# Will this change to a Trainium2 kernel pass its check?

The kernel runs 3 model parts in a row (vith, minicpm2, bitnet) on the 8 cores of one Trainium2 chip. It is written with Tile and Bass and kept as a source tree under src/, which a build step joins into one file. The check builds it, runs it in the instruction-level simulator with the race detector on, and compares the outputs with a reference. The source before the change passes.

## The change

~~~diff
--- a/src/common/norm.py
+++ b/src/common/norm.py
@@ -2,7 +2,7 @@
 from src.common.section import wait
 BANK, STAT_BANK = 2, 7
 WIDE = 12 * 32
-_LIVES = (("v0", "start", "v_mlp"), ("v1", "start", "v_mlp"), ("ma", "v_mlp", "m_ab"), ("mb", "v_mlp", "b_mlp"), ("mc", "m_ab", "b_attn"), ("b", "m_c", "end"))
+_LIVES = (("v0", "start", "v_mlp"), ("v1", "start", "v_mlp"), ("ma", "v_mlp", "m_ab"), ("mb", "v_mlp", "b_attn"), ("mc", "m_ab", "b_mlp"), ("b", "m_c", "end"))
 ENTRIES = [
     (f"nm_{kind}_{name}", (128, size), dtype, first, last)
     for name, first, last in _LIVES
--- a/src/minicpm2/mlp.py
+++ b/src/minicpm2/mlp.py
@@ -38,11 +38,11 @@
     k.dve.mark(k.nc.vector.memset(k.sb["m_wo2"][64:128, :], 0.0))
     k.finish(dve=["m_wdown", "m_wo2"])
     yield
-def down(k, part, every=None):
+def down(k, part, every=None, banks=BANKS):
     sb, n = k.sb, part.name
     yield from partial.project(
         k, part, sb[f"m_part{n}"][:], range(TILES),
         lambda s, m: sb["m_wdown"][:, s, m * 128 : (m + 1) * 128], lambda s: sb[f"m_hid{n}"][:, s, :],
-        HID_TILES, BANKS, ["m_wdown", f"m_hid{n}"], every,
+        HID_TILES, banks, ["m_wdown", f"m_hid{n}"], every,
     )
 
--- a/src/minicpm2/oproj.py
+++ b/src/minicpm2/oproj.py
@@ -1,13 +1,13 @@
 from src.common import exchange, partial
 from src.minicpm2.config import TILES
 BANKS = (0, 1)
-def run(k, part):
+def run(k, part, banks=BANKS):
     sb, n = k.sb, part.name
     w, mix = (sb["m_wo01"], sb["m_wo2"]), (sb[f"m_mix01{n}"], sb[f"m_mix2{n}"])
     yield from partial.project(
         k, part, sb[f"m_part{n}"][:], range(TILES),
         lambda s, m: w[s][:, m * 128 : (m + 1) * 128], lambda s: mix[s][:],
-        2, BANKS, ["m_wo01", "m_wo2", f"m_mix01{n}", f"m_mix2{n}"],
+        2, banks, ["m_wo01", "m_wo2", f"m_mix01{n}", f"m_mix2{n}"],
     )
 def share(k, part):
     exchange.swap(k, k.sb[f"m_rs{part.name}"][:], k.sb[f"m_part{part.name}"][:])
--- a/src/minicpm2/plan.py
+++ b/src/minicpm2/plan.py
@@ -23,13 +23,13 @@
     ("m_t1", (128, 2, 256), F32, "m_ab", "m_c"),
     ("m_t2", (128, 2, 256), F32, "m_ab", "m_c"),
     ("m_vt", (DIM, TOKENS), BF16, "m_ab", "m_c"),
-    ("m_q01", (128, TOKENS), BF16, "m_ab", "b_attn"),
-    ("m_kq", (128, TOKENS), BF16, "m_ab", "b_attn"),
-    ("m_k2", (128, TOKENS), BF16, "m_ab", "b_attn"),
-    ("m_v", (128, 5, DIM), BF16, "m_ab", "b_attn"),
-    ("m_p", (128, 3, TOKENS), BF16, "v_qkv", "b_attn"),
-    ("m_stat", (128, 6, 4), F32, "m_ab", "b_attn"),
-    ("m_rowsall", (20, CORES, WIDTH), BF16, "tail", "end"),
+    ("m_q01", (128, TOKENS), BF16, "m_ab", "b_oproj"),
+    ("m_kq", (128, TOKENS), BF16, "m_ab", "b_oproj"),
+    ("m_k2", (128, TOKENS), BF16, "m_ab", "b_oproj"),
+    ("m_v", (128, 5, DIM), BF16, "m_ab", "b_oproj"),
+    ("m_p", (128, 3, TOKENS), BF16, "v_qkv", "b_oproj"),
+    ("m_stat", (128, 6, 4), F32, "m_ab", "b_oproj"),
+    ("m_rowsall", (32, CORES, WIDTH), BF16, "tail", "end"),
     ("m_rowsa", (12, WIDTH), BF16, "m_c", "end"),
     ("rows0", (32, WIDTH), BF16, "m_ab", "end"),
     ("rows1", (32, WIDTH), BF16, "m_ab", "end"),
@@ -37,8 +37,8 @@
 ]
 _LIVES = {
     "a": (("m_ab", "m_ab"), "m_ab", ("m_ab", "m_ab"), "m_c"),
-    "b": (("m_c", "b_attn"), "b_mlp", ("tail", "tail"), "tail"),
-    "c": (("m_ab", "m_ab"), "m_c", ("b_oproj", "b_mlp"), "tail"),
+    "b": (("m_ab", "m_ab"), "m_c", ("b_oproj", "b_mlp"), "b_mlp"),
+    "c": (("m_c", "b_oproj"), "b_oproj", ("b_mlp", "tail"), "tail"),
 }
 for _p in THIRDS:
     _n, _w = _p.name, _p.width
@@ -51,7 +51,7 @@
         (f"m_mix01{_n}", (128, _p.count), BF16, _attn[0], _oproj),
         (f"m_mix2{_n}", (128, _p.count), BF16, _attn[0], _oproj),
         (f"m_part{_n}", (128, CORES, TILES * _w), BF16, _oproj, _out),
-        (f"m_rs{_n}", (128, CORES, TILES * _w), BF16, {"a": "v_mlp", "b": "b_attn", "c": "m_ab"}[_n], _out),
+        (f"m_rs{_n}", (128, CORES, TILES * _w), BF16, {"a": "v_mlp", "b": "m_ab", "c": "b_attn"}[_n], _out),
         (f"m_hid{_n}", (128, HID_TILES, _p.count), BF16, *_mlp),
         (f"m_y{_n}", (128, TILES, _w), BF16, _out, "end"),
     ]
--- a/src/schedule.py
+++ b/src/schedule.py
@@ -64,65 +64,68 @@
     m_oproj.share(k, A)
     weave(k, "m_firstc", _v1_to_m(k), (stream.beside(2), 0, 1), (m_norms.keep_input(k, B), 3, 1))
     m_norms.share(k, C)
+    weave(k, "m_attnb0", m_attention.run(k, B, (0,)), (warm(k, 0, 4, 2), 0, 1))
     weave(k, "m_norm2a", m_norms.second(k, A), (m_norms.keep_input(k, C), 2, 1))
     m_norms.share(k, A)
-    weave(k, "m_qkvc", m_qkv.run(k, C), (v_output.turn(k, V0, (6, 7)), 0, 1), (stream.beside(6), 0, 1))
+    weave(k, "m_attnb1", m_attention.run(k, B, (1,)), (v_output.turn(k, V0, (1, 2)), 0, 1), (warm(k, 0, 4, 3), 0, 1))
     v_output.store(k, V0)
-    weave(k, "m_gatea", m_mlp.gate_up(k, A, every=12, lag=1), (m_attention.run(k, C, (0,)), 0, 1))
-    weave(k, "m_downa", m_mlp.down(k, A), (m_attention.run(k, C, (1,)), 0, 1))
+    weave(k, "m_gatea", m_mlp.gate_up(k, A, every=12, lag=1), (m_attention.run(k, B, (2,)), 0, 1), (stream.beside(6), 0, 1))
+    weave(k, "m_downa", m_mlp.down(k, A))
     m_oproj.share(k, A)
-    weave(k, "m_attnc2", m_attention.run(k, C, (2,)), (v_output.turn(k, V1, (0, 1)), 0, 1))
-    v_output.store(k, V1)
+    weave(k, "m_qkvc", m_qkv.run(k, C), (v_output.turn(k, V1, (6, 7)), 0, 1))
     k.stage = "m_c"
     weave(k, "b_first", _a_to_bitnet(k))
     b_norms.share(k)
-    weave(k, "m_oprojc", m_oproj.run(k, C))
-    m_oproj.share(k, C)
-    weave(k, "m_attnb0", m_attention.run(k, B, (0, 1)), (m_output.turn(k, A, (0, 1)), 3, 1))
+    weave(k, "m_oprojb", m_oproj.run(k, B, banks=(0, 1, 3, 4)))
+    m_oproj.share(k, B)
+    v_output.store(k, V1)
+    weave(k, "m_attnc0", m_attention.run(k, C, (0,)), (m_output.turn(k, A, (1, 2)), 0, 1), (warm(k, 0, 4, 3), 0, 1))
 def _a_to_bitnet(k):
     yield from m_output.finish(k, A)
     yield from b_norms.first(k, k.dve.count)
 def _bitnet(k, stream):
     k.stage = "b_attn"
-    weave(k, "b_qkv", b_qkv.run(k))
+    weave(k, "b_qkv", b_qkv.run(k), (b_norms.keep_input(k), 0, 1))
     b_qkv.share(k)
-    weave(k, "m_norm2c", m_norms.second(k, C), (b_norms.keep_input(k), 1, 1))
-    m_norms.share(k, C)
     b_norms.slices(k)
+    weave(k, "m_attnc1", m_attention.run(k, C, (1,)), (stream.beside(5), 0, 1), (warm(k, 0, 4, 2), 0, 1))
     m_output.store(k, A)
-    weave(k, "m_attnb2", m_attention.run(k, B, (2,)), (stream.beside(5), 0, 1))
-    weave(k, "b_rope", b_rope.run(k), (warm(k, 3, 3, 2), 0, 1))
-    weave(k, "b_scores", b_scores.run(k), (warm(k, 3, 3, 2), 0, 1))
+    weave(k, "b_rope", b_rope.run(k), (warm(k, 3, 2, 2), 0, 1))
+    weave(k, "m_norm2b", m_norms.second(k, B))
+    m_norms.share(k, B)
+    weave(k, "b_scores", b_scores.run(k), (warm(k, 3, 2, 2), 0, 1))
     weave(k, "b_mix", b_mix.run(k))
     b_mix.share(k)
     k.stage = "b_oproj"
-    weave(k, "m_gatec0", m_mlp.gate_up(k, C, 0, 2, every=12), (stream.beside(4), 0, 1))
+    weave(k, "m_attnc2", m_attention.run(k, C, (2,)), (m_mlp.gate_up(k, B, 0, 2, every=12), 0, 1), (stream.beside(4), 0, 1))
     weave(k, "b_oproj", b_oproj.run(k))
     b_oproj.share(k)
-    weave(k, "m_gatec1", m_mlp.gate_up(k, C, 2, 4, every=12), (stream.beside(4), 0, 1))
+    weave(k, "m_oprojc", m_oproj.run(k, C, banks=(0, 1, 4, 5)), (stream.beside(4), 0, 1))
+    m_oproj.share(k, C)
+    weave(k, "m_gateb1", m_mlp.gate_up(k, B, 2, 4, every=12), (stream.beside(2), 0, 1))
     k.stage = "b_mlp"
-    weave(k, "b_norm2", b_norms.second(k), (m_oproj.run(k, B), 0, 1))
+    weave(k, "b_norm2", b_norms.second(k), (m_mlp.down(k, B, every=4), 0, 2))
     b_norms.share(k)
     m_oproj.share(k, B)
-    weave(k, "m_downc", m_mlp.down(k, C), (stream.beside(2), 0, 1))
-    m_oproj.share(k, C)
-    weave(k, "b_gate", b_mlp.gate(k), (m_norms.second(k, B), 1, 1), (stream.beside(4), 0, 1))
-    m_norms.share(k, B)
-    weave(k, "b_up", b_mlp.up(k), (stream.beside(4), 0, 1))
+    weave(k, "m_norm2c", m_norms.second(k, C))
+    m_norms.share(k, C)
+    weave(k, "b_gate", b_mlp.gate(k), (stream.beside(4), 0, 1))
+    weave(k, "b_up", b_mlp.up(k), (m_output.finish(k, B), 1, 1), (stream.beside(4), 0, 1))
     b_mlp.share(k)
     v_output.to_dram(k)
     m_output.to_dram(k, A)
+    weave(k, "m_gatec0", m_mlp.gate_up(k, C, 0, 2, every=12), (m_output.turn(k, B, (6, 7)), 0, 1))
+    m_output.store(k, B)
     k.stage = "tail"
-    weave(k, "m_gateb", m_mlp.gate_up(k, B, every=12), (m_output.finish(k, C), 1, 1))
-    weave(k, "m_downb", m_mlp.down(k, B), (m_output.turn(k, C, (6, 7)), 0, 1))
-    m_oproj.share(k, B)
-    m_output.store(k, C)
+    weave(k, "m_gatec1", m_mlp.gate_up(k, C, 2, 4, every=12))
     weave(k, "b_down", b_down.run(k))
     b_down.store(k)
-    m_output.to_dram(k, C)
-    weave(k, "m_finb", m_output.finish(k, B))
-    weave(k, "m_rowsb", m_output.turn(k, B, (6, 7)))
-    m_output.store_last(k, B)
+    weave(k, "m_downc", m_mlp.down(k, C, banks=(0, 1, 3, 4)))
+    m_oproj.share(k, C)
+    m_output.to_dram(k, B)
+    weave(k, "m_finc", m_output.finish(k, C))
+    weave(k, "m_rowsc", m_output.turn(k, C, (6, 7)))
+    m_output.store_last(k, C)
 def run(k, stream):
     k.stage = "start"
     _start(k, stream)
~~~

## Review

The diff reorders the calls in src/schedule.py, changes the lives of thirds B and C in src/minicpm2/plan.py, and passes new PSUM banks to project. Which calls stand unchanged around the hunk, which stages does the schedule set, and what is still running when m_attnb0 starts?

~~~text
$ cat -n src/schedule.py | sed -n '1,80p'
1	from src.bitnet import cache as b_cache, down as b_down, mix as b_mix, mlp as b_mlp, norms as b_norms, oproj as b_oproj, qkv as b_qkv, rope as b_rope, scores as b_scores, tables as b_tables
2	from src.common import consts, vectors
3	from src.common.matmul import warm
4	from src.common.parts import A, B, C, V0, V1
5	from src.common.section import weave
6	from src.minicpm2 import attention as m_attention, mlp as m_mlp, norms as m_norms, oproj as m_oproj, output as m_output, qkv as m_qkv, tables as m_tables
7	from src.vith import attention as v_attention, embed, mlp as v_mlp, norms as v_norms, oproj as v_oproj, output as v_output, qkv as v_qkv
8	STAGES = ["start", "v_qkv", "v_attn", "v_mlp", "m_ab", "m_c", "b_attn", "b_oproj", "b_mlp", "tail", "end"]
9	def _start(k, stream):
10	    embed.load(k)
11	    embed.load_vectors(k)
12	    weave(k, "vectors_clear", vectors.clear(k))
13	    consts.build(k)
14	    stream.now(3)
15	    vectors.load(k)
16	    weave(k, "embed", embed.turn(k))
17	    for half in (V0, V1):
18	        weave(k, f"v_first{half.name}", v_norms.first(k, half))
19	        v_norms.share(k, half)
20	    m_tables.load(k, k.nc.sync)
21	    b_tables.load(k, k.nc.sync)
22	    m_tables.build(k)
23	    weave(k, "vectors", vectors.turn(k, 3))
24	    for half in (V0, V1):
25	        weave(k, f"v_bias{half.name}", v_norms.add_bias(k, half, "vith_b_o"))
26	    weave(k, "warm_start", warm(k, 3, 1, 8))
27	def _vith(k, stream):
28	    k.stage = "v_qkv"
29	    weave(k, "v_qkv0", v_qkv.run(k, V0), (stream.beside(6), 0, 1))
30	    weave(k, "v_qkv1", v_qkv.run(k, V1), (stream.beside(6), 0, 1))
31	    weave(k, "m_tables", m_tables.turn(k))
32	    weave(k, "b_tables", b_tables.build(k))
33	    k.stage = "v_attn"
34	    weave(k, "v_attn0", v_attention.run(k, V0), (stream.beside(6), 0, 1), (warm(k, 0, 6, 3), 0, 1))
35	    weave(k, "v_oproj0", v_oproj.run(k, V0))
36	    v_oproj.share(k, V0)
37	    weave(k, "v_attn1", v_attention.run(k, V1), (stream.beside(2), 0, 1), (warm(k, 0, 6, 3), 0, 1))
38	    weave(k, "v_norm0", v_norms.second(k, V0), (v_oproj.run(k, V1), 0, 1))
39	    v_norms.share(k, V0)
40	    v_oproj.share(k, V1)
41	    weave(k, "b_keys", b_cache.turns(k, [(lo, min(60, lo + 8), 3 + i % 5, i % 2 == 0) for i, lo in enumerate(range(0, 60, 8))]), (m_mlp.clear(k), 4, 1))
42	    k.stage = "v_mlp"
43	    weave(k, "v_up0", v_norms.second(k, V1), (v_mlp.up(k, V0, banks=(0, 1, 3, 4), lag=3), 0, 1), (stream.beside(6), 0, 1))
44	    v_norms.share(k, V1)
45	    weave(k, "v_down0", v_mlp.down(k, V0), (stream.beside(3), 0, 1))
46	    v_oproj.share(k, V0)
47	    weave(k, "v_up1", v_mlp.up(k, V1), (stream.beside(4), 0, 1))
48	    weave(k, "v_down1", v_mlp.down(k, V1, every=5), (_v0_to_m(k), 0, 1), (stream.beside(2), 0, 1))
49	    m_norms.share(k, A)
50	    m_norms.share(k, B)
51	    v_oproj.share(k, V1)
52	def _v0_to_m(k):
53	    yield from v_output.finish(k, V0)
54	    for part in (A, B):
55	        yield from m_norms.first(k, part, k.dve.count)
56	def _v1_to_m(k):
57	    yield from v_output.finish(k, V1)
58	    yield from m_norms.first(k, C, k.dve.count)
59	def _minicpm2(k, stream):
60	    k.stage = "m_ab"
61	    weave(k, "m_qkva", warm(k, 3, 1, 8), (m_qkv.run(k, A), 0, 1), (m_norms.keep_input(k, A), 0, 1))
62	    weave(k, "m_attna", m_attention.run(k, A), (m_qkv.run(k, B), 0, 1), (stream.beside(5), 0, 1))
63	    weave(k, "m_oproja", m_oproj.run(k, A))
64	    m_oproj.share(k, A)
65	    weave(k, "m_firstc", _v1_to_m(k), (stream.beside(2), 0, 1), (m_norms.keep_input(k, B), 3, 1))
66	    m_norms.share(k, C)
67	    weave(k, "m_norm2a", m_norms.second(k, A), (m_norms.keep_input(k, C), 2, 1))
68	    m_norms.share(k, A)
69	    weave(k, "m_qkvc", m_qkv.run(k, C), (v_output.turn(k, V0, (6, 7)), 0, 1), (stream.beside(6), 0, 1))
70	    v_output.store(k, V0)
71	    weave(k, "m_gatea", m_mlp.gate_up(k, A, every=12, lag=1), (m_attention.run(k, C, (0,)), 0, 1))
72	    weave(k, "m_downa", m_mlp.down(k, A), (m_attention.run(k, C, (1,)), 0, 1))
73	    m_oproj.share(k, A)
74	    weave(k, "m_attnc2", m_attention.run(k, C, (2,)), (v_output.turn(k, V1, (0, 1)), 0, 1))
75	    v_output.store(k, V1)
76	    k.stage = "m_c"
77	    weave(k, "b_first", _a_to_bitnet(k))
78	    b_norms.share(k)
79	    weave(k, "m_oprojc", m_oproj.run(k, C))
80	    m_oproj.share(k, C)
~~~

Lines 59-80 are the order before the change; the diff shows that attention of B now runs beside warm, v_output.turn with banks (1, 2) and gate_up of A. Hazards so far: shared PSUM banks, live ranges in the arena, exchange counts. Which banks, tiles, waits and marks does src/minicpm2/attention.py use for those calls?

~~~text
$ cat -n src/minicpm2/attention.py | sed -n '1,80p'
1	from src.common import attention
2	from src.common.section import wait
3	from src.minicpm2.config import DIM, HEADS, PART_TILES, TILE_SIZES, TILE_STARTS
4	def _operands(sb, j):
5	    if j == 0:
6	        return sb["m_q01"][0:64, :], sb["m_kq"][0:64, :]
7	    return (sb["m_q01"] if j == 1 else sb["m_kq"])[64:128, :], sb["m_k2"][64:128, :]
8	def _score(k, j, at, rows):
9	    sb, pe, end = k.sb, k.nc.tensor, at + rows
10	    q, key = _operands(sb, j)
11	    def go(ps):
12	        pe.matmul(ps, lhsT=q[:, at:end], rhs=key[:, 0:end], start=True, stop=False)
13	        return pe.matmul(ps[:, at:end], lhsT=sb["ident"][0:rows, 0:rows], rhs=sb["causal"][0:rows, 0:rows], start=False, stop=True)
14	    return go
15	def _mix(k, part, j):
16	    sb, nc, n = k.sb, k.nc, part.name
17	    row = 64 if j == 1 else 0
18	    def go(bank):
19	        ps = k.bank(bank, DIM, part.count, row0=row)
20	        last = PART_TILES[n][-1]
21	        for c in range(last + 1):
22	            rows, lo = TILE_SIZES[c], max(0, TILE_STARTS[c] - part.first)
23	            mm = nc.tensor.matmul(ps[:, lo:], lhsT=sb["m_v"][0:rows, c, :], rhs=sb[f"m_pt{n}"][0:rows, j, c, lo:], start=c == 0, stop=c == last)
24	        wait(nc.vector, k.pe, k.pe.mark(mm))
25	        return k.dve, k.dve.mark(nc.vector.tensor_copy(sb[f"m_mix{2 if j == 2 else '01'}{n}"][row : row + DIM, :], ps))
26	    return go
27	def run(k, part, heads=range(HEADS)):
28	    sb, n = k.sb, part.name
29	    units, mixes = [], {}
30	    for j in heads:
31	        for i in PART_TILES[n]:
32	            at, rows = TILE_STARTS[i], TILE_SIZES[i]
33	            store = sb[f"m_pt{n}"][:, j, 0 : i + 1, at - part.first : at - part.first + rows]
34	            units.append(attention.Unit(rows, at + rows, _score(k, j, at, rows), TILE_STARTS[0 : i + 1], store))
35	        mixes[len(units) - 1] = _mix(k, part, j)
36	    if 2 in heads:
37	        k.dve.mark(k.nc.vector.memset(sb[f"m_mix2{n}"][64:128, :], 0.0))
38	    yield from attention.run(k, units, sb["m_p"], sb["m_stat"], mixes, by_act=lambda u: u % 2 == 0)
39	    banks, names = attention.banks(units), [f"m_pt{n}", "m_p", "m_stat"]
40	    k.finish(
41	        pe=[*banks, *names, *(["m_q01"] if set(heads) - {2} else []), *(["m_kq"] if set(heads) - {1} else []), *(["m_k2"] if set(heads) - {0} else []), "m_v", "ident", "causal"],
42	        act=[*banks, *names],
43	        dve=[*banks, *names, *[f"m_mix{m}{n}" for m in ("01", "2") if set(heads) & ({0, 1} if m == "01" else {2})]],
44	    )
45	    yield
~~~

Lines 17-45 showed per-head units, a _mix that copies on the vector engine, and a finish list containing attention.banks(units). The banks themselves were not shown. Which banks does src/common/attention.py take for scores, transposes and mixes, and in which engine order?

~~~text
$ cat -n src/common/attention.py | sed -n '1,80p'
1	from src.common.hw import ALU, FN, X
2	from src.common.section import wait
3	S_BANKS, T_BANKS = (3, 4, 5), (6, 7)
4	RING = 3
5	def banks(units):
6	    return (*S_BANKS[: len(units)], *T_BANKS[: len(units)])
7	class Unit:
8	    def __init__(self, rows, keys, score, starts, store):
9	        self.rows, self.keys, self.score, self.starts, self.store = rows, keys, score, starts, store
10	def run(k, units, p_ring, stat, mixes, by_act):
11	    pe, dve, act = k.nc.tensor, k.nc.vector, k.nc.scalar
12	    n = len(units)
13	    scored, peaked, exped, normed, turned, stored = ({} for _ in range(6))
14	    free = {}
15	    ident = k.sb["ident"]
16	    def score(u):
17	        unit = units[u]
18	        if u - 3 in exped:
19	            wait(pe, k.act, exped[u - 3])
20	        scored[u] = k.pe.mark(unit.score(k.bank(S_BANKS[u % 3], unit.rows, unit.keys)))
21	    def peak(u):
22	        unit, st = units[u], stat[0 : units[u].rows, u, :]
23	        ps = k.bank(S_BANKS[u % 3], unit.rows, unit.keys)
24	        wait(dve, k.pe, scored[u])
25	        peaked[u] = k.dve.mark(dve.reduce_max(st[:, 0:1], ps, axis=X, negate=True))
26	        wait(act, k.dve, peaked[u])
27	        if u - RING in turned:
28	            wait(act, k.pe, turned[u - RING])
29	        p = p_ring[0 : unit.rows, u % RING, 0 : unit.keys]
30	        exped[u] = k.act.mark(act.activation(p, ps, FN.Exp, bias=st[:, 0:1], accum_out=st[:, 1:2]))
31	    def turn(u):
32	        unit, st = units[u], stat[0 : units[u].rows, u, :]
33	        p = p_ring[0 : unit.rows, u % RING, :]
34	        wait(dve, k.act, exped[u])
35	        wait(dve, k.dve, k.dve.mark(dve.reciprocal(st[:, 2:3], st[:, 1:2])))
36	        normed[u] = k.dve.mark(dve.tensor_scalar(p[:, 0 : unit.keys], p[:, 0 : unit.keys], st[:, 2:3], None, op0=ALU.mult))
37	        if u % 2 in free:
38	            wait(pe, *free[u % 2])
39	        wait(pe, k.dve, normed[u])
40	        ps = k.bank16(T_BANKS[u % 2], 128, len(unit.starts) * unit.rows)
41	        for c, at in enumerate(unit.starts):
42	            tr = pe.transpose(ps[:, c * unit.rows : (c + 1) * unit.rows], p[:, at : at + 128], ident[0 : unit.rows, 0 : unit.rows])
43	        turned[u] = k.pe.mark(tr)
44	    def store(u):
45	        unit = units[u]
46	        src = k.bank16(T_BANKS[u % 2], 128, len(unit.starts) * unit.rows).rearrange("p (c n) -> p c n", n=unit.rows)
47	        line, engine, copy = (k.act, act, act.copy) if by_act(u) else (k.dve, dve, dve.tensor_copy)
48	        wait(engine, k.pe, turned[u])
49	        stored[u] = free[u % 2] = (line, line.mark(copy(unit.store, src)))
50	    def mix(u):
51	        for v in range(max(0, u - 1), u + 1):
52	            wait(pe, *stored[v])
53	        free[u % 2] = mixes[u](T_BANKS[u % 2])
54	    score(0)
55	    for step in range(n + 2):
56	        if step + 1 < n:
57	            score(step + 1)
58	        if step < n:
59	            peak(step)
60	        yield
61	        if 0 <= step - 1 < n:
62	            turn(step - 1)
63	        if 0 <= step - 2 < n:
64	            store(step - 2)
65	            if step - 2 in mixes:
66	                mix(step - 2)
~~~

Lines 3-10 gave scores banks 3, 4, 5 and mixes 6 and 7, cut to the number of units; lines 38 and 55-66 order units within one run only. What does the section module do across weaves: who waits for finish lists of banks and tiles, and how does weave interleave?

~~~text
$ cat -n src/common/section.py | sed -n '1,80p'
1	from contextlib import contextmanager
2	SETS = 3
3	class Line:
4	    def __init__(self, tc, name):
5	        self.sem, self.count = tc.alloc_semaphore(name), 0
6	    def mark(self, inst):
7	        inst.then_inc(self.sem, 1)
8	        self.count += 1
9	        return self.count
10	def wait(engine, line, count):
11	    if count:
12	        engine.wait_ge(line.sem, count)
13	class Lines:
14	    def __init__(self, tc):
15	        self.sets = [{n: Line(tc, f"{n}{i}") for n in ("pe", "act", "dve", "pool")} for i in range(SETS)]
16	        self.turn = 0
17	    def next(self):
18	        self.turn += 1
19	        lines = self.sets[self.turn % SETS]
20	        for line in lines.values():
21	            line.count = 0
22	        return lines
23	@contextmanager
24	def section(k, name):
25	    lines = k.lines.next()
26	    k.pe, k.act, k.dve, k.pool = (lines[n] for n in ("pe", "act", "dve", "pool"))
27	    k.done = {}
28	    with k.tc.tile_critical(name=name, done=k.done):
29	        yield
30	        for line in lines.values():
31	            if line.count:
32	                k.done.setdefault((line.sem, line.count), [])
33	def weave(k, name, main, *others):
34	    with section(k, name):
35	        for i, _ in enumerate(main):
36	            for stage, first, every in others:
37	                if i >= first and (i - first) % every == 0:
38	                    next(stage, None)
39	        for stage, _, _ in others:
40	            for _ in stage:
41	                pass
~~~

Lines 23-41 run every woven stage inside one tile_critical section on one of three semaphore sets. Which banks does each stage in the changed weaves take, and where are finish, bank, beside and warm defined?

~~~text
$ grep -rnE 'BANKS?\b.*=|BANKS?\b.*in|def (finish|bank|bank16|beside|warm|turn|project|swap|share|second|first|keep_input|gate_up|down|alloc|tile_critical|place|store|store_last|to_dram)\b|k\.bank(16)?\(' src
src/minicpm2/output.py:5:def finish(k, part):
src/minicpm2/output.py:7:    yield from residual.add(k, k.sb[f"m_x{n}"][:], k.sb[f"m_rs{n}"][:], norm.BANK, scale=DAMP, copy16=k.sb[f"m_y{n}"][:], keep=False)
src/minicpm2/output.py:8:def turn(k, part, banks):
src/minicpm2/output.py:10:def store(k, part):
src/minicpm2/output.py:12:def to_dram(k, *parts):
src/minicpm2/output.py:15:def store_last(k, part):
src/minicpm2/tables.py:17:def turn(k):
src/minicpm2/tables.py:24:        ps = k.bank16(c, 128, 512)
src/minicpm2/mlp.py:6:BANKS = (0, 1)
src/minicpm2/mlp.py:7:def gate_up(k, part, lo=0, hi=HID_TILES, every=None, lag=0):
src/minicpm2/mlp.py:35:    k.finish(pe=[*BANKS, "m_wgate", "m_wup", f"m_hall{n}"], act=[*BANKS, "m_gate"], dve=[*BANKS, "m_gate", f"m_hid{n}"])
src/minicpm2/mlp.py:41:def down(k, part, every=None):
src/minicpm2/attention.py:19:        ps = k.bank(bank, DIM, part.count, row0=row)
src/minicpm2/qkv.py:7:    ps = k.bank(bank, rows, part.count)
src/minicpm2/qkv.py:20:    ps = k.bank(bank, 128, n)
src/minicpm2/qkv.py:31:    ps = k.bank16(bank, rows, len(tiles) * DIM)
src/minicpm2/qkv.py:55:    ps = k.bank(1, 128, part.count)
src/minicpm2/norms.py:8:def share(k, part):
src/minicpm2/norms.py:10:def first(k, part, x_at=0):
src/minicpm2/norms.py:14:def keep_input(k, part):
src/minicpm2/norms.py:20:def second(k, part):
src/minicpm2/norms.py:23:    x_at, _ = yield from residual.add(k, x, sb[f"m_rs{n}"][:], norm.BANK, scale=DAMP)
src/minicpm2/oproj.py:3:BANKS = (0, 1)
src/minicpm2/oproj.py:12:def share(k, part):
src/common/norm.py:3:BANK, STAT_BANK = 2, 7
src/common/norm.py:30:    mean = k.bank(STAT_BANK, 128, n)
src/common/norm.py:40:    k.finish(pe=[STAT_BANK, "ones", *k.named(x16)], dve=[STAT_BANK, f"nm_xg_{tag}", *k.named(x, gain)], act=[f"nm_sq_{tag}", f"nm_xg_{tag}"])
src/common/norm.py:66:    row, ps = k.sb[f"nm_row_{tag}"][:, 0:n], k.bank(STAT_BANK, 128, n, col0=256)
src/common/norm.py:78:    k.finish(pe=[STAT_BANK, "ones", f"nm_sq_{tag}"], act=[STAT_BANK, "eps", f"nm_row_{tag}"], dve=[f"nm_row_{tag}", f"nm_xg_{tag}", *k.named(out, *([bias] if bias is not None else []))])
src/common/partial.py:3:def project(k, part, out, tiles, lhs, rhs, steps, banks, reads, every=None):
src/common/stream.py:39:    def beside(self, count):
src/common/rows.py:2:def turn(k, out, y, banks):
src/common/rows.py:6:        ps = k.bank16(b, n, w * 128)
src/common/vectors.py:29:def turn(k, bank):
src/common/vectors.py:30:    ps = k.bank16(bank, 128, TOTAL)
src/common/attention.py:3:S_BANKS, T_BANKS = (3, 4, 5), (6, 7)
src/common/attention.py:20:        scored[u] = k.pe.mark(unit.score(k.bank(S_BANKS[u % 3], unit.rows, unit.keys)))
src/common/attention.py:23:        ps = k.bank(S_BANKS[u % 3], unit.rows, unit.keys)
src/common/attention.py:31:    def turn(u):
src/common/attention.py:40:        ps = k.bank16(T_BANKS[u % 2], 128, len(unit.starts) * unit.rows)
(111 lines in all)
~~~

The grep was cut at 40 of 111 lines; it gave norm.BANK 2, STAT_BANK 7, and (0, 1) for mlp and oproj, but not where finish and bank are defined. The plan's new lives and the new bank lists need those rules. Which lines place entries by stage, define finish and bank, and bound memory?

~~~text
$ grep -rnE 'STAGES|ENTRIES|def finish|def bank|tile_critical|\.stage\b|tile_pool|arena|SBUF' src
src/main.py:3:from src.common.arena import Arena
src/main.py:8:from src.schedule import STAGES, run
src/main.py:15:    arena = Arena(nc, consts.ENTRIES + vectors.ENTRIES + norm.ENTRIES + vith.ENTRIES + minicpm2.ENTRIES + bitnet.ENTRIES, STAGES)
src/main.py:16:    k = Kernel(tc, ins, outs, arena)
src/main.py:18:    receivers = [name for name in arena.sb if name.startswith(RECEIVERS)]
src/main.py:20:        run(k, Stream(k, vith.LOADS + bitnet.KEYS + minicpm2.LOADS + bitnet.LOADS, STAGES))
src/minicpm2/output.py:5:def finish(k, part):
src/minicpm2/plan.py:10:ENTRIES = [
src/minicpm2/plan.py:46:    ENTRIES += [
src/schedule.py:8:STAGES = ["start", "v_qkv", "v_attn", "v_mlp", "m_ab", "m_c", "b_attn", "b_oproj", "b_mlp", "tail", "end"]
src/schedule.py:28:    k.stage = "v_qkv"
src/schedule.py:33:    k.stage = "v_attn"
src/schedule.py:42:    k.stage = "v_mlp"
src/schedule.py:60:    k.stage = "m_ab"
src/schedule.py:76:    k.stage = "m_c"
src/schedule.py:86:    k.stage = "b_attn"
src/schedule.py:98:    k.stage = "b_oproj"
src/schedule.py:103:    k.stage = "b_mlp"
src/schedule.py:115:    k.stage = "tail"
src/schedule.py:127:    k.stage = "start"
src/common/norm.py:6:ENTRIES = [
src/common/section.py:28:    with k.tc.tile_critical(name=name, done=k.done):
src/common/arena.py:39:        print(f"SBUF plan: {top - base} bytes from {base} of {nc.sbuf_usable_end}")
src/common/arena.py:40:        self.slab = nc.alloc_sbuf_tensor("arena", [128, (top - nc.sbuf_base) // 2], BF16)
src/common/stream.py:5:        self.name, self.src, self.stage, self.view, self.cut = name, src, stage, view, cut
src/common/stream.py:23:        assert self.stages.index(load.stage) <= self.stages.index(k.stage), f"{load.name} is not due in {k.stage}"
src/common/consts.py:4:ENTRIES = [
src/common/vectors.py:10:ENTRIES = [("vec_rows", (128, 128), BF16, "start", "start"), ("vec", (128, TOTAL), F32, "start", "end")]
src/common/vectors.py:21:    with k.tc.tile_critical(name="vectors_load", done=done):
src/common/attention.py:5:def banks(units):
src/common/kernel.py:4:    def __init__(self, tc, ins, outs, arena):
src/common/kernel.py:6:        self.sb, self.banks = arena, arena.banks
src/common/kernel.py:9:    def bank(self, i, rows, cols, row0=0, col0=0):
src/common/kernel.py:11:    def bank16(self, i, rows, cols, row0=0, col0=0):
src/common/kernel.py:14:    def finish(self, **used):
src/vith/output.py:6:def finish(k, part):
src/vith/plan.py:11:ENTRIES = [
src/vith/plan.py:31:    ENTRIES += [
src/build.py:3:The modules import each other as usual, by full path: "from src.common.arena import place", "from src.common import arena".
src/bitnet/plan.py:9:ENTRIES = [
~~~

The grep listed where entries, stages and banks are set: main.py line 15 hands all ENTRIES and STAGES to src/common/arena.py, and stream.py line 23 asserts a load is not early; m_gateb1 moves beside(2) from b_mlp to b_oproj. How does the arena place entries whose lives the diff changes, and what guards a reused byte?

~~~text
$ cat -n src/common/arena.py | sed -n '1,70p'
1	from concourse import mybir
2	from src.common.hw import BF16, F32
3	ALIGN = 64
4	SPARE = 1024
5	def bytes_of(shape, dtype):
6	    n = mybir.dt.size(dtype)
7	    for d in shape[1:]:
8	        n *= d
9	    return -(-n // ALIGN) * ALIGN
10	def lay(entries, stages, base, limit):
11	    spans = {}
12	    for order, (name, shape, dtype, first, last) in enumerate(entries):
13	        a, b = stages.index(first), stages.index(last)
14	        assert a <= b and name not in spans, name
15	        spans[name] = (bytes_of(shape, dtype), a, b, order)
16	    queue = sorted(spans, key=lambda n: (-(spans[n][2] - spans[n][1]) * spans[n][0], spans[n][3]))
17	    for _ in range(50):
18	        placed, out = [], {}
19	        for name in queue:
20	            size, a, b, _ = spans[name]
21	            at = base
22	            for lo, hi in sorted((lo, hi) for lo, hi, c, d in placed if not (d < a or b < c)):
23	                if lo - at >= size:
24	                    break
25	                at = max(at, hi)
26	            if at + size > limit:
27	                break
28	            placed.append((at, at + size, a, b))
29	            out[name] = at
30	        else:
31	            return out, max(hi for _, hi, _, _ in placed)
32	        queue.remove(name)
33	        queue.insert(max(0, len(out) // 2), name)
34	    raise AssertionError(f"{name}: no room for {size} bytes")
35	class Arena:
36	    def __init__(self, nc, entries, stages):
37	        base = -(-nc.sbuf_base // ALIGN) * ALIGN
38	        at, top = lay(entries, stages, base, nc.sbuf_usable_end - SPARE)
39	        print(f"SBUF plan: {top - base} bytes from {base} of {nc.sbuf_usable_end}")
40	        self.slab = nc.alloc_sbuf_tensor("arena", [128, (top - nc.sbuf_base) // 2], BF16)
41	        self.sb = {e[0]: nc.alloc_sbuf_tensor_at(e[0], list(e[1]), e[2], offset=at[e[0]]) for e in entries}
42	        self.name_of = {t.name: n for n, t in self.sb.items()}
43	        self.banks = [nc.alloc_psum_tensor(f"bank{i}", [128, 512], F32) for i in range(8)]
44	    def __getitem__(self, name):
45	        return self.sb[name]
~~~

Lines 10-34 place entries apart only where their stages meet, and fail if no room is left; a tile used past its life may share bytes with another. Attention of C now reaches b_oproj and reads causal and ident, which the diff does not lengthen. Do the lives, widths and load stages in src/minicpm2/plan.py cover every new use?

~~~text
$ cat -n src/minicpm2/plan.py | sed -n '1,75p'
1	from src.common.hw import BF16, CORES, F32, MESH, TOKENS
2	from src.common.parts import THIRDS
3	from src.common.stream import Load
4	from src.minicpm2.config import DIM, HEADS, HIDDEN, HID_TILES, PART_TILES, TILES, WIDTH
5	SHARDS = {
6	    **{f"minicpm2_w_{n}": (None, MESH) for n in ("q", "k", "v", "gate", "up")},
7	    **{f"minicpm2_w_{n}": (MESH, None) for n in ("o", "down")},
8	}
9	PARTS = (HEADS + 2) * DIM
10	ENTRIES = [
11	    ("m_wqkv", (128, TILES, PARTS), BF16, "v_qkv", "m_c"),
12	    ("m_wo01", (128, WIDTH), BF16, "v_attn", "b_mlp"),
13	    ("m_wo2", (128, WIDTH), BF16, "v_attn", "b_mlp"),
14	    ("m_wgate", (128, TILES, HIDDEN), BF16, "v_attn", "tail"),
15	    ("m_wup", (128, TILES, HIDDEN), BF16, "v_attn", "tail"),
16	    ("m_wdown", (128, HID_TILES, WIDTH), BF16, "v_attn", "tail"),
17	    ("m_turn", (128, 128), BF16, "start", "m_c"),
18	    ("m_scale", (128, 2), F32, "start", "m_c"),
19	    ("m_trig", (128, 2, 4, 128), BF16, "start", "v_qkv"),
20	    ("m_cos", (128, TOKENS), BF16, "start", "m_c"),
21	    ("m_sin", (128, TOKENS), BF16, "start", "m_c"),
22	    ("m_raw", (128, 2, 256), BF16, "m_ab", "m_c"),
23	    ("m_t1", (128, 2, 256), F32, "m_ab", "m_c"),
24	    ("m_t2", (128, 2, 256), F32, "m_ab", "m_c"),
25	    ("m_vt", (DIM, TOKENS), BF16, "m_ab", "m_c"),
26	    ("m_q01", (128, TOKENS), BF16, "m_ab", "b_attn"),
27	    ("m_kq", (128, TOKENS), BF16, "m_ab", "b_attn"),
28	    ("m_k2", (128, TOKENS), BF16, "m_ab", "b_attn"),
29	    ("m_v", (128, 5, DIM), BF16, "m_ab", "b_attn"),
30	    ("m_p", (128, 3, TOKENS), BF16, "v_qkv", "b_attn"),
31	    ("m_stat", (128, 6, 4), F32, "m_ab", "b_attn"),
32	    ("m_rowsall", (20, CORES, WIDTH), BF16, "tail", "end"),
33	    ("m_rowsa", (12, WIDTH), BF16, "m_c", "end"),
34	    ("rows0", (32, WIDTH), BF16, "m_ab", "end"),
35	    ("rows1", (32, WIDTH), BF16, "m_ab", "end"),
36	    ("m_gate", (128, 512), F32, "m_ab", "tail"),
37	]
38	_LIVES = {
39	    "a": (("m_ab", "m_ab"), "m_ab", ("m_ab", "m_ab"), "m_c"),
40	    "b": (("m_c", "b_attn"), "b_mlp", ("tail", "tail"), "tail"),
41	    "c": (("m_ab", "m_ab"), "m_c", ("b_oproj", "b_mlp"), "tail"),
42	}
43	for _p in THIRDS:
44	    _n, _w = _p.name, _p.width
45	    _attn, _oproj, _mlp, _out = _LIVES[_n]
46	    ENTRIES += [
47	        (f"m_x{_n}", (128, TILES, _w), F32, "m_ab", _out),
48	        (f"m_h{_n}", (128, TILES, _w), BF16, "m_ab" if _n == "c" else "v_mlp", _mlp[0]),
49	        (f"m_hall{_n}", (128, CORES, TILES * _w), BF16, "v_mlp", _mlp[1]),
50	        (f"m_pt{_n}", (128, HEADS, max(PART_TILES[_n]) + 1, _p.count), BF16, *_attn),
51	        (f"m_mix01{_n}", (128, _p.count), BF16, _attn[0], _oproj),
52	        (f"m_mix2{_n}", (128, _p.count), BF16, _attn[0], _oproj),
53	        (f"m_part{_n}", (128, CORES, TILES * _w), BF16, _oproj, _out),
54	        (f"m_rs{_n}", (128, CORES, TILES * _w), BF16, {"a": "v_mlp", "b": "b_attn", "c": "m_ab"}[_n], _out),
55	        (f"m_hid{_n}", (128, HID_TILES, _p.count), BF16, *_mlp),
56	        (f"m_y{_n}", (128, TILES, _w), BF16, _out, "end"),
57	    ]
58	def _tiles(name, p=128, cols=slice(None)):
59	    return lambda k: k.ins[name][:, cols].rearrange("(t p) m -> p t m", p=p)
60	def _part(lo, hi):
61	    return lambda t: t[:, :, lo:hi]
62	LOADS = [
63	    Load("m_wqkv", _tiles("minicpm2_w_q", cols=slice(0, 128)), "v_qkv", _part(0, 128)),
64	    Load("m_wqkv", _tiles("minicpm2_w_k"), "v_qkv", _part(128, 192)),
65	    Load("m_wqkv", _tiles("minicpm2_w_q", cols=slice(128, 192)), "v_qkv", _part(192, 256)),
66	    Load("m_wqkv", _tiles("minicpm2_w_v"), "v_qkv", _part(256, 320)),
67	    Load("m_wo01", lambda k: k.ins["minicpm2_w_o"][0:128, :], "v_attn"),
68	    Load("m_wo2", lambda k: k.ins["minicpm2_w_o"][128:192, :], "v_attn", lambda t: t[0:64, :]),
69	    Load("m_wgate", _tiles("minicpm2_w_gate"), "v_attn", cut=4),
70	    Load("m_wup", _tiles("minicpm2_w_up"), "v_attn", cut=4),
71	    Load("m_wdown", lambda k: k.ins["minicpm2_w_down"][0:384, :].rearrange("(t p) m -> p t m", p=128), "v_attn", lambda t: t[:, 0:3, :], cut=3),
72	    Load("m_wdown", lambda k: k.ins["minicpm2_w_down"][384:480, :], "v_attn", lambda t: t[32:128, 3, :]),
73	]
~~~

Printed lives cover the new uses: new m_q01 to m_stat and third C reach b_oproj, m_norm2b ends by b_attn. Causal and ident are not set there. Open: causal's life, rows tiles of B and C, load stages behind beside(2), and banks of the BitNet stages woven with m_output.finish. What do their definitions say?

~~~text
$ grep -rnE 'm_rows|rows0|rows1|f"rows|\("(causal|ident)"|^ *[A-Z_]*BANKS? *=|Load\("b_|\("b_w|\bp\.width|Part\(|BANK\b.*b_' src
src/main.py:10:RECEIVERS = ("v_hall", "v_rs", "m_hall", "m_rs", "b_hall", "b_mine", "b_xs", "b_hidall", "b_outall", "m_rowsall")
src/minicpm2/output.py:4:    return k.sb[{"a": "m_rowsa", "b": "rows0", "c": "rows1"}[part.name]][0 : part.width, :]
src/minicpm2/output.py:16:    exchange.gather(k, k.sb["m_rowsall"][:], _rows(k, part))
src/minicpm2/output.py:17:    k.nc.sync.dma_start(k.outs[1][part.cols, :].rearrange("(r n) f -> n r f", n=part.width), k.sb["m_rowsall"][:])
src/minicpm2/mlp.py:6:BANKS = (0, 1)
src/minicpm2/plan.py:32:    ("m_rowsall", (20, CORES, WIDTH), BF16, "tail", "end"),
src/minicpm2/plan.py:33:    ("m_rowsa", (12, WIDTH), BF16, "m_c", "end"),
src/minicpm2/plan.py:34:    ("rows0", (32, WIDTH), BF16, "m_ab", "end"),
src/minicpm2/plan.py:35:    ("rows1", (32, WIDTH), BF16, "m_ab", "end"),
src/minicpm2/oproj.py:3:BANKS = (0, 1)
src/schedule.py:124:    weave(k, "m_rowsb", m_output.turn(k, B, (6, 7)))
src/common/parts.py:10:V0 = Part("0", 0, 32, 0)
src/common/parts.py:11:V1 = Part("1", 32, 32, 256)
src/common/parts.py:13:A = Part("a", 0, 12, 0)
src/common/parts.py:14:B = Part("b", 12, 20, 96)
src/common/parts.py:15:C = Part("c", 32, 32, 256)
src/common/consts.py:5:    ("ident", (128, 128), BF16, "start", "end"),
src/common/consts.py:12:    ("causal", (128, 128), BF16, "start", "end"),
src/common/consts.py:23:    for name in ("ident", "ident32"):
src/vith/output.py:5:    return k.sb[f"rows{part.name}"][:, 0:WIDTH]
src/vith/mlp.py:7:BANKS = (0, 1)
src/vith/oproj.py:3:BANKS = (0, 1)
src/bitnet/down.py:5:BANK = 7
src/bitnet/down.py:15:    k.finish(pe=[BANK, "b_hidall", "b_wdown"], dve=[BANK, "b_x1s", "b_out"])
src/bitnet/mix.py:21:    k.finish(pe=[MIX_BANK, NEW_BANK, "b_v", "b_pt", "b_pn", "ones"], dve=[MIX_BANK, NEW_BANK, "b_mnew", "b_t", "b_mix"])
src/bitnet/mlp.py:18:    k.finish(pe=[GATE_BANK, "b_ht", "b_wgate"], dve=["b_ht", "b_hall"], act=[GATE_BANK, "b_ht", "b_hall", "b_relu"])
src/bitnet/mlp.py:33:    k.finish(pe=[UP_BANK, TURN_BANK, "b_ht", "b_wup", "b_hid", "ident"], dve=[UP_BANK, TURN_BANK, "b_relu", "b_hid", "b_hidt"])
src/bitnet/rope.py:24:        pe=[TURN_BANK, ROT_BANK, "b_mine", "ident", "b_rot", "b_t"],
src/bitnet/rope.py:25:        dve=[TURN_BANK, ROT_BANK, "b_t", "b_q", "b_k", "b_prod"],
src/bitnet/plan.py:13:    ("b_wqkv", (128, TILES, QKV), BF16, "m_ab", "b_attn"),
src/bitnet/plan.py:14:    ("b_wo", (128, TILES, OUT_COLS), BF16, "b_attn", "b_oproj"),
src/bitnet/plan.py:15:    ("b_wgate", (128, TILES, HIDDEN), BF16, "b_oproj", "tail"),
src/bitnet/plan.py:16:    ("b_wup", (128, TILES, HIDDEN), BF16, "b_oproj", "tail"),
src/bitnet/plan.py:17:    ("b_wdown", (HID, CORES * HID_TILES, OUT_COLS), BF16, "b_mlp", "end"),
src/bitnet/plan.py:56:KEYS = [Load("b_kraw", _pairs("bitnet_k_past"), "v_qkv", cut=6)]
src/bitnet/plan.py:58:    Load("b_wqkv", _tiles("bitnet_w_q"), "m_ab", _part(0, Q_COLS), cut=5),
src/bitnet/plan.py:59:    Load("b_wqkv", _tiles("bitnet_w_k"), "m_ab", _part(Q_COLS, KV_END)),
src/bitnet/plan.py:60:    Load("b_wqkv", _tiles("bitnet_w_v"), "m_ab", _part(KV_END, QKV)),
src/bitnet/plan.py:61:    Load("b_v", _pairs("bitnet_v_past"), "m_ab", cut=6),
src/bitnet/plan.py:62:    Load("b_wo", _tiles("bitnet_w_o"), "b_attn", cut=5),
(52 lines in all)
~~~

Causal and ident end at "end"; rows tiles are rows0 for B, rows1 for C, and the 32 rows match C. Still open: numbers of UP_BANK and TURN_BANK beside m_output.finish, and the count of loads due by the end of b_oproj. Which numbers and cuts are set?

~~~text
$ grep -rnE 'Load\(|_BANK[A-Z_, ]* = |cut\b|def beside|range\(count|self\.(todo|loads|queue|at|next)\b|def warm|STAT_BANK = ' src
src/minicpm2/plan.py:63:    Load("m_wqkv", _tiles("minicpm2_w_q", cols=slice(0, 128)), "v_qkv", _part(0, 128)),
src/minicpm2/plan.py:64:    Load("m_wqkv", _tiles("minicpm2_w_k"), "v_qkv", _part(128, 192)),
src/minicpm2/plan.py:65:    Load("m_wqkv", _tiles("minicpm2_w_q", cols=slice(128, 192)), "v_qkv", _part(192, 256)),
src/minicpm2/plan.py:66:    Load("m_wqkv", _tiles("minicpm2_w_v"), "v_qkv", _part(256, 320)),
src/minicpm2/plan.py:67:    Load("m_wo01", lambda k: k.ins["minicpm2_w_o"][0:128, :], "v_attn"),
src/minicpm2/plan.py:68:    Load("m_wo2", lambda k: k.ins["minicpm2_w_o"][128:192, :], "v_attn", lambda t: t[0:64, :]),
src/minicpm2/plan.py:69:    Load("m_wgate", _tiles("minicpm2_w_gate"), "v_attn", cut=4),
src/minicpm2/plan.py:70:    Load("m_wup", _tiles("minicpm2_w_up"), "v_attn", cut=4),
src/minicpm2/plan.py:71:    Load("m_wdown", lambda k: k.ins["minicpm2_w_down"][0:384, :].rearrange("(t p) m -> p t m", p=128), "v_attn", lambda t: t[:, 0:3, :], cut=3),
src/minicpm2/plan.py:72:    Load("m_wdown", lambda k: k.ins["minicpm2_w_down"][384:480, :], "v_attn", lambda t: t[32:128, 3, :]),
src/common/norm.py:3:BANK, STAT_BANK = 2, 7
src/common/partial.py:8:    groups = [(128, part.count, [[(lhs(s, m), rhs(s)) for s in range(steps)] for m in cut]) for cut in cuts]
src/common/stream.py:4:    def __init__(self, name, src, stage, view=lambda t: t[:], cut=1):
src/common/stream.py:5:        self.name, self.src, self.stage, self.view, self.cut = name, src, stage, view, cut
src/common/stream.py:7:        return [(self, i) for i in range(self.cut)]
src/common/stream.py:10:        if self.cut == 1:
src/common/stream.py:13:        lo, hi = i * n // self.cut, (i + 1) * n // self.cut
src/common/stream.py:18:        self.queue = [piece for load in loads for piece in load.pieces()]
src/common/stream.py:22:        k, (load, i) = self.k, self.queue.pop(0)
src/common/stream.py:36:        for _ in range(count):
src/common/stream.py:39:    def beside(self, count):
src/common/stream.py:41:        for _ in range(count):
src/common/attention.py:3:S_BANKS, T_BANKS = (3, 4, 5), (6, 7)
src/common/matmul.py:25:def warm(k, bank, steps, count):
src/common/matmul.py:27:        for _ in range(count):
src/vith/plan.py:48:    Load("v_wv", _perm("vith_w_v"), "start"),
src/vith/plan.py:49:    Load("v_wq", _perm("vith_w_q"), "start"),
src/vith/plan.py:50:    Load("v_wk", _perm("vith_w_k"), "start"),
src/vith/plan.py:51:    Load("v_wo", _rows("vith_w_o", DIM), "start"),
src/vith/plan.py:52:    Load("v_wup", _rows("vith_w_up"), "start", cut=5),
src/vith/plan.py:53:    Load("v_wdown", _rows("vith_w_down"), "start", cut=5),
src/bitnet/mix.py:6:MIX_BANK, NEW_BANK = 7, 5
src/bitnet/mlp.py:6:GATE_BANK, UP_BANK, TURN_BANK = 4, 5, 6
src/bitnet/rope.py:5:TURN_BANK, ROT_BANK = 0, 1
src/bitnet/plan.py:56:KEYS = [Load("b_kraw", _pairs("bitnet_k_past"), "v_qkv", cut=6)]
src/bitnet/plan.py:58:    Load("b_wqkv", _tiles("bitnet_w_q"), "m_ab", _part(0, Q_COLS), cut=5),
src/bitnet/plan.py:59:    Load("b_wqkv", _tiles("bitnet_w_k"), "m_ab", _part(Q_COLS, KV_END)),
src/bitnet/plan.py:60:    Load("b_wqkv", _tiles("bitnet_w_v"), "m_ab", _part(KV_END, QKV)),
src/bitnet/plan.py:61:    Load("b_v", _pairs("bitnet_v_past"), "m_ab", cut=6),
src/bitnet/plan.py:62:    Load("b_wo", _tiles("bitnet_w_o"), "b_attn", cut=5),
(44 lines in all)
~~~

BitNet gate, up and turn take banks 4, 5, 6, apart from norm bank 2. The cuts give 14 ViTh, 6 keys, 18 MiniCPM2 pieces and 18 BitNet pieces up to b_wo; b_wgate, b_wup and b_wdown were cut off. What stages and cuts have they, and where do wider bank lists enter?

~~~text
$ grep -rnE 'Load\("b_w[gud]|banks\[|len\(banks\)|\*banks|banks\)|stream\.now' src
src/minicpm2/output.py:8:def turn(k, part, banks):
src/minicpm2/output.py:9:    yield from rows.turn(k, _rows(k, part), k.sb[f"m_y{part.name}"][:], banks)
src/minicpm2/attention.py:41:        pe=[*banks, *names, *(["m_q01"] if set(heads) - {2} else []), *(["m_kq"] if set(heads) - {1} else []), *(["m_k2"] if set(heads) - {0} else []), "m_v", "ident", "causal"],
src/minicpm2/attention.py:42:        act=[*banks, *names],
src/minicpm2/attention.py:43:        dve=[*banks, *names, *[f"m_mix{m}{n}" for m in ("01", "2") if set(heads) & ({0, 1} if m == "01" else {2})]],
src/schedule.py:14:    stream.now(3)
src/common/partial.py:15:    k.finish(pe=[*banks, *reads], dve=[*banks, *k.named(out)], act=[*banks, *k.named(out)])
src/common/rows.py:2:def turn(k, out, y, banks):
src/common/matmul.py:3:    assert lag < len(banks)
src/common/matmul.py:7:        free[banks[g % len(banks)]] = take(g, ps, count)
src/common/matmul.py:9:        bank = banks[g % len(banks)]
src/common/kernel.py:10:        return self.banks[i][row0 : row0 + rows, col0 : col0 + cols]
src/common/kernel.py:12:        view = self.banks[i][row0 : row0 + rows, :].bitcast(BF16)
src/common/kernel.py:19:            listed.extend((self.banks[t] if isinstance(t, int) else self.sb[t])[:] for t in things)
src/vith/output.py:9:def turn(k, part, banks):
src/vith/output.py:10:    yield from rows.turn(k, _rows(k, part), k.sb[f"v_y{part.name}"][:], banks)
src/vith/mlp.py:21:    k.finish(pe=[*banks, "v_wup", f"v_hall{n}"], act=[*banks, "vec", f"v_hid{n}"])
src/vith/attention.py:25:    k.finish(pe=[*banks, *names, "v_q", "v_k", "v_v", "ident"], act=[*banks, *names], dve=[*banks, *names, f"v_mix{part.name}"])
src/bitnet/plan.py:63:    Load("b_wgate", _tiles("bitnet_w_gate"), "b_oproj", cut=5),
src/bitnet/plan.py:64:    Load("b_wup", _tiles("bitnet_w_up"), "b_oproj", cut=5),
src/bitnet/plan.py:65:    Load("b_wdown", _tiles("bitnet_w_down", HID), "b_mlp", cut=8),
src/bitnet/scores.py:67:        pe=[*banks, "b_kt", "b_q", "b_prod", "one32", "b_st", "ident32", "ident", "b_p"],
src/bitnet/scores.py:68:        dve=[*banks, "b_st", "b_stat", "b_p", "b_pt"],
~~~

The cuts are 5, 5 and 8: ten pieces due in b_oproj and eight in b_mlp, as beside now asks; matmul.py lines 7-9 key reuse by bank. Open: exchange order, since m_rsb starts at m_ab, m_rsc at b_attn and shares swap places. In src/common/exchange.py, how do swap and gather protect receivers?

~~~text
$ cat -n src/common/exchange.py | sed -n '1,70p'
1	from contextlib import contextmanager
2	from src.common.hw import CORES, GROUP
3	SEMS = 48
4	@contextmanager
5	def opened(k, receivers):
6	    outs = [(k.sb[r] if isinstance(r, str) else r)[:] for r in receivers]
7	    with k.tc.collective(replica_groups=GROUP, shared_outs=outs, sems=SEMS) as k.cc:
8	        k.slots = iter(k.cc.sems)
9	        yield
10	def _move(k, out, calls, how):
11	    got = next(k.slots)
12	    n = sum(k.cc.remote_dma_broadcast_einops(dst, src, remote_sem=got, **{how: pattern}) for dst, src, pattern in calls)
13	    k.cc.wait_inc(got, n, acquire=[out])
14	def gather(k, out, mine):
15	    _move(k, out, [(out, mine, "R p f -> S p R f")], "repeat")
16	def swap(k, out, parts):
17	    _move(k, out, [(out, parts, "R p S f -> S p R f")], "rearrange")
18	def rows_everywhere(k, out, rows, parts):
19	    calls, at = [], 0
20	    for part in parts:
21	        calls.append((out[part.cols, :], rows[at : at + part.width, :], "R p f -> S (R p) f"))
22	        at += part.width
23	    _move(k, out, calls, "repeat")
24	def sequences_to_owner(k, mine, qkv, q_cols):
25	    q_end = CORES * q_cols
26	    q = mine[:, 0:q_end].rearrange("a (r f) -> a r f", r=CORES)
27	    kv = mine[:, q_end:].rearrange("a (c r f) -> a c r f", c=2, r=CORES)
28	    _move(k, mine, [
29	        (q, qkv[:, 0:q_cols], "R (S a) f -> S a R f"),
30	        (kv, qkv[:, q_cols:].rearrange("n (c f) -> n c f", c=2), "R (S a) c f -> S a c R f"),
31	    ], "rearrange")
32	def rows_to_owner(k, mine, cols):
33	    _move(k, mine, [(mine.rearrange("a (r f) -> a r f", r=CORES), cols, "R (S a) f -> S a R f")], "rearrange")
34	def columns_to_owner(k, mine, rows):
35	    _move(k, mine, [(mine, rows, "R a (S f) -> S (R a) f")], "rearrange")
~~~

The exchange lines gave each move its own semaphore, waited with acquire of its out, and show no ready signal from a receiver in `_move`; order there likely rests on earlier moves. The new share order supplies such moves for m_rs and m_hall of B and C. Total arena fit, b_norms.keep_input beside b_qkv, and lives of BitNet receivers remain open. Does the check agree that the kernel passes?

## Verdict

1. The change runs thirds A, B, C in order instead of A, C, B.
2. Lives: arena.py lines 18-29 part only tiles whose stages meet. In plan.py, new m_q01 to m_stat and C's m_pt and m_mix reach b_oproj, where m_attnc2 and m_oprojc run; ident and causal reach "end". nm_mb covers m_norm2b, nm_mc covers m_norm2c.
3. Banks: attention keeps within 3-7, its companions 0, 1, 2; BitNet gate, up and turn take 4, 5, 6 against norm bank 2. Four-bank projections of minicpm2 are woven with no PSUM stage; matmul.py lines 7-9 key reuse by bank, partial.py line 15 finishes them.
4. Loads: b_wgate and b_wup are ten pieces due in b_oproj, which asks for 4+4+2; b_wdown is eight, due in b_mlp, which asks for 4+4.
5. Rows: C has width 32, and m_rowsall becomes 32.
6. Weightiest risk: a peer writes m_rs or m_hall too early, since `_move` in exchange.py shows no ready signal of its own. The second swap of B follows down, fed by the gather that every core sends after m_norm2b; C likewise after m_norm2c. The first swap of C follows b_oproj, likely fed by b_mix.share, sent after each core's m_oprojb.
7. Open: total arena fit, b_norms.keep_input beside b_qkv, and lives of BitNet receivers; each likely holds.

Forecast: passes.

## The check

~~~text
tile_stack_vith_minicpm2_bitnet.py: 50 modules, 1679 lines
Relative error of output 0 in the simulator: 3.357e-03
Relative error of output 1 in the simulator: 3.805e-03
Relative error of output 2 in the simulator: 6.495e-03
1 passed
~~~

## What the pass rests on

The check printed 1 passed, with errors of 3.357e-03, 3.805e-03 and 6.495e-03, so the kernel passes. The bank pairs given to the turns beside attention now keep two woven stages apart. On which waits does src/common/rows.py reuse its banks, and would pair (6, 7) be ordered against attention.py lines 31-53?

~~~text
$ cat -n src/common/rows.py | sed -n '1,30p'
1	from src.common.section import wait
2	def turn(k, out, y, banks):
3	    nc, tiles, n = k.nc, y.shape[1], y.shape[2]
4	    for i, (b, lo) in enumerate(zip(banks, range(0, tiles, 8))):
5	        w = min(8, tiles - lo)
6	        ps = k.bank16(b, n, w * 128)
7	        for t in range(w):
8	            tr = nc.tensor.transpose(ps[:, t * 128 : (t + 1) * 128], y[:, lo + t, :], k.sb["ident"][:])
9	        v = k.pe.mark(tr)
10	        name, line, engine, copy = ("act", k.act, nc.scalar, nc.scalar.copy) if i % 2 == 0 else ("dve", k.dve, nc.vector, nc.vector.tensor_copy)
11	        wait(engine, k.pe, v)
12	        line.mark(copy(out[:, lo * 128 : (lo + w) * 128], ps))
13	        k.finish(pe=["ident", b, *k.named(y)], **{name: [b, *k.named(out)]})
14	        yield
~~~

The same pass leaves the pair choice in src/schedule.py as the candidate: m_attnb1 gives banks (1, 2) to v_output.turn and m_attnc0 gives (1, 2) to m_output.turn, both beside attention. Which exact lines hold these pairs in the changed file, so that one pair alone can be put back to (6, 7)?

~~~text
$ grep -rnE 'turn\(k, (V0|V1|A|B|C), \(' src/schedule.py
70:    weave(k, "m_attnb1", m_attention.run(k, B, (1,)), (v_output.turn(k, V0, (1, 2)), 0, 1), (warm(k, 0, 4, 3), 0, 1))
75:    weave(k, "m_qkvc", m_qkv.run(k, C), (v_output.turn(k, V1, (6, 7)), 0, 1))
82:    weave(k, "m_attnc0", m_attention.run(k, C, (0,)), (m_output.turn(k, A, (1, 2)), 0, 1), (warm(k, 0, 4, 3), 0, 1))
117:    weave(k, "m_gatec0", m_mlp.gate_up(k, C, 0, 2, every=12), (m_output.turn(k, B, (6, 7)), 0, 1))
127:    weave(k, "m_rowsc", m_output.turn(k, C, (6, 7)))
~~~

rows.py lines 8-12 show that the first bank is copied on the scalar engine after a wait on the tensor engine; line 70 of src/schedule.py holds the pair (1, 2) in m_attnb1. Does pair (6, 7) there let the transposes of attention.py lines 40-43 overwrite bank 6 while that copy reads it?

The pair (1, 2) in m_attnb1 keeps the output rows of V0 off T_BANKS (6, 7) of attention. With (6, 7), the turn fills bank 6 after the first attention step and copies it on the scalar engine. The first transposes of attention into bank 6 wait for normed[0], which follows exped[0], and exped[0] stands ahead of that copy on the scalar engine. No wait read so far orders those transposes after the copy, so the race detector should report an unordered read and write in bank 6.

~~~diff
--- a/src/schedule.py
+++ b/src/schedule.py
@@ -67,7 +67,7 @@
     weave(k, "m_attnb0", m_attention.run(k, B, (0,)), (warm(k, 0, 4, 2), 0, 1))
     weave(k, "m_norm2a", m_norms.second(k, A), (m_norms.keep_input(k, C), 2, 1))
     m_norms.share(k, A)
-    weave(k, "m_attnb1", m_attention.run(k, B, (1,)), (v_output.turn(k, V0, (1, 2)), 0, 1), (warm(k, 0, 4, 3), 0, 1))
+    weave(k, "m_attnb1", m_attention.run(k, B, (1,)), (v_output.turn(k, V0, (6, 7)), 0, 1), (warm(k, 0, 4, 3), 0, 1))
     v_output.store(k, V0)
     weave(k, "m_gatea", m_mlp.gate_up(k, A, every=12, lag=1), (m_attention.run(k, B, (2,)), 0, 1), (stream.beside(6), 0, 1))
     weave(k, "m_downa", m_mlp.down(k, A))
~~~

PsumBankConflict: worker 1 raised it in section m_attnb1, between the scalar copy of rows.py line 12 reading bank 6 and the tensor transposes of attention.py line 42 writing bank 6.

~~~text
tile_stack_vith_minicpm2_bitnet.py: 50 modules, 1679 lines
E   concourse.bass_interp.WorkerRaceCondition: Worker process crashed during simulation: 1 (exit code 1), 2 (exit code 1), 3 (exit code 1), 7 (exit code 1)
E   Worker 1 raised bass_rust.PsumBankConflict: PSUM bank conflict (core 0): PE WRITE(bank6) and the earlier Activation READ(bank6) both use PSUM bank 6, partitions 0-31, and nothing orders them: the earlier instruction is Activation instruction #97 and engine PE is only synchronized with Activation instructions through #96. Two engines may not access one 2048-byte PSUM bank within the same 32-partition quadrant at the same time, reads included and whether or not their bytes overlap (here partitions 0-31 on Activation and 0-127 on PE): the bank is one single-ported RAM per partition and the hardware does not arbitrate. On trn2 the NEFF runs to completion and NRT reports TRAINIUM_NC_ERROR_TYPE_PSUM_COLLISION (NRT_EXEC_COMPLETED_WITH_ERR, code 1004), a colliding read can return corrupted data and a colliding Activation or DVE write is mostly dropped; measured for every pairing of a PE write, an Activation read or write and a DVE read or write in one block, clean across quadrants and across banks. Order the two with a semaphore wait, or put them on different banks. (neuron-cc's schedule
E   Prior Instruction I-2138 : ACT TensorCopy wait:S[pe1]>=51 out=[dt.bfloat16@timed_kernel/rows0_181_set:[[1536, 32], [1, 1024]]] in=[dt.bfloat16@bank6_set:[[1024, 32], [1, 1024]]]  update:S[act1]++1 layer=timed_kernel
E   Current Instruction I-2158 :  PE Matmult wait:S[dve1]>=54 out=[dt.bfloat16@bank6_set:[[1024, 128], [1, 80]]] in=[dt.bfloat16@timed_kernel/ident_94_set:[[128, 80], [1, 80]], dt.bfloat16@timed_kernel/m_p_177_set:[[1536, 80], [1, 128]]] start_tensor_calc=True stop_tensor_calc=True is_transpose=True tile_size=(128, 128) tile_position=(0, 0)  layer=timed_kernel
E   Prior READ AP: PhysicalAccessPattern(ap=[[1024, 32], [1, 1024]], offset=0, dtype=dt.bfloat16, dynamic_ap_info=None, memref='bank6', memsetref='bank6_set', shape_register=None, bass_ap=None)
E   Current WRITE AP: PhysicalAccessPattern(ap=[[1024, 128], [1, 80]], offset=0, dtype=dt.bfloat16, dynamic_ap_info=None, memref='bank6', memsetref='bank6_set', shape_register=None, bass_ap=None)
E   Prior Instruction Traceback:
E     File "test_sim_stack_vith_minicpm2_bitnet.py", line 1161, in test_tile_stack_vith_minicpm2_bitnet
E       _rtest()
E     File "test_sim_stack_vith_minicpm2_bitnet.py", line 867, in test_tile_stack_vith_minicpm2_bitnet
E       _ret = tile_stack_vith_minicpm2_bitnet_kernel(tc, ins, outs)
E     File "src/main.py:20, in tile_stack_vith_minicpm2_bitnet_kernel
E       schedule__run(k, common_stream__Stream(k, vith_plan__LOADS + bitnet_plan__KEYS + minicpm2_plan__LOADS + bitnet_plan__LOADS, schedule__STAGES))
E     File "src/schedule.py:133, in schedule__run
E       schedule___minicpm2(k, stream)
E     File "src/schedule.py:70, in schedule___minicpm2
E       common_section__weave(k, "m_attnb1", minicpm2_attention__run(k, common_parts__B, (1,)), (vith_output__turn(k, common_parts__V0, (6, 7)), 0, 1), (common_matmul__warm(k, 0, 4, 3), 0, 1))
E     File "src/common/section.py:38, in common_section__weave
E       next(stage, None)
E     File "src/vith/output.py:10, in vith_output__turn
E       yield from common_rows__turn(k, vith_output___rows(k, part), k.sb[f"v_y{part.name}"][:], banks)
E     File "src/common/rows.py:12, in common_rows__turn
E       line.mark(copy(out[:, lo * 128 : (lo + w) * 128], ps))
E   Current Instruction Traceback:
E     File "test_sim_stack_vith_minicpm2_bitnet.py", line 1161, in test_tile_stack_vith_minicpm2_bitnet
E       _rtest()
E     File "test_sim_stack_vith_minicpm2_bitnet.py", line 867, in test_tile_stack_vith_minicpm2_bitnet
E       _ret = tile_stack_vith_minicpm2_bitnet_kernel(tc, ins, outs)
E     File "src/main.py:20, in tile_stack_vith_minicpm2_bitnet_kernel
E       schedule__run(k, common_stream__Stream(k, vith_plan__LOADS + bitnet_plan__KEYS + minicpm2_plan__LOADS + bitnet_plan__LOADS, schedule__STAGES))
E     File "src/schedule.py:133, in schedule__run
E       schedule___minicpm2(k, stream)
E     File "src/schedule.py:70, in schedule___minicpm2
E       common_section__weave(k, "m_attnb1", minicpm2_attention__run(k, common_parts__B, (1,)), (vith_output__turn(k, common_parts__V0, (6, 7)), 0, 1), (common_matmul__warm(k, 0, 4, 3), 0, 1))
E     File "src/common/section.py:35, in common_section__weave
E       for i, _ in enumerate(main):
E     File "src/minicpm2/attention.py:38, in minicpm2_attention__run
E       yield from common_attention__run(k, units, sb["m_p"], sb["m_stat"], mixes, by_act=lambda u: u % 2 == 0)
E     File "src/common/attention.py:62, in common_attention__run
E       turn(step - 1)
E     File "src/common/attention.py:42, in turn
E       tr = pe.transpose(ps[:, c * unit.rows : (c + 1) * unit.rows], p[:, at : at + 128], ident[0 : unit.rows, 0 : unit.rows])
E   (The other workers' errors are in this exception's `raised`, and on stderr.)
1 failed
~~~

## Why

In m_attnb1, weave runs attention of B and v_output.turn of V0 in one section. Attention transposes into banks 6 and 7, while the pair (1, 2) in src/schedule.py puts the turn elsewhere; the check passed so. With (6, 7) in that line alone, the run failed: worker 1 raised PsumBankConflict between the scalar copy of rows.py line 12, reading bank 6, and the transpose of attention.py line 42, writing it. The message counts the copy as Activation #97 and has PE synchronized only through #96. This isolates that pair; arena fit, exchange order and the other moves were not isolated by a run.

In these runs, output turns woven beside attention held on banks outside 3 to 7, and one failed on bank 6, where nothing ordered its copy before attention's transpose.

Read before the verdict: src/schedule.py:1-80, src/minicpm2/attention.py:1-80, src/common/attention.py:1-80, src/common/section.py:1-80, src/common/arena.py:1-70, src/minicpm2/plan.py:1-75, src/common/exchange.py:1-70.
